# Will this change to a Trainium2 kernel pass its check?

The kernel runs 3 model parts in a row (llama1b, internvit, internlm) on the 8 cores of one Trainium2 chip. It is written with Tile and Bass and kept as a source tree under src/, which a build step joins into one file. The check builds it, runs it in the instruction-level simulator with the race detector on, and compares the outputs with a reference. The source before the change passes.

## The change

~~~diff
--- a/src/common/stream.py
+++ b/src/common/stream.py
@@ -12,7 +12,7 @@
     region: str | None = None
 class Stream:
     def __init__(self, ctx, loads):
-        self.ctx, self.todo, self.here, self.gate = ctx, list(loads), {}, None
+        self.ctx, self.todo, self.here, self.begun, self.gate = ctx, list(loads), {}, set(), None
     def _start(self):
         load = self.todo.pop(0)
         a = load.parts[0][0].shape[1]
@@ -30,8 +30,9 @@
                     after(self.ctx.tc, dma, self.gate, "weights behind an exchange")
                     self.gate = None
         self.here[load.name] = view
+        self.begun.add(load.name)
     def fetch(self, name):
-        while name not in self.here:
+        while name not in self.begun:
             self._start()
     def hold(self, until, inst):
         self.fetch(until)
@@ -42,4 +43,6 @@
 def row_tiles(w, first=0, count=None):
     v = w.rearrange("(t p) n -> p t n", p=P)
     return v if count is None else v[:, :, first : first + count]
+def block(name, w, col, k, region=None):
+    return Load(name, [(row_tiles(w, 512 * col, 512)[:, 8 * k : 8 * k + 8, :], 0)], region=region)
 
--- a/src/internlm/mlp.py
+++ b/src/internlm/mlp.py
@@ -23,32 +23,33 @@
 def hidden(ctx, h, sq, r):
     nc, tile = ctx.nc, ctx.arena.tile
     hid = tile("m.hid", [P, FT, T], BF16)
-    row = r[:].unsqueeze(1).to_broadcast([P, 2, T])
-    for i in range(FT // 2):
+    for i in range(FT // 4):
         bank = {}
         for name in ("gate", "up"):
-            w = ctx.stream.take(f"m.{name}{i}")
-            bank[name] = ctx.arena.bank("m.ffn", [P, 2 * T], F32)[:, : 2 * T].rearrange("p (f t) -> p f t", f=2)
-            for f in range(2):
-                first = accumulate(nc, bank[name][:, f, :], ((w[:, k, f * P : (f + 1) * P], h[:, k, :]) for k in range(DT)))
-            if i == 0 and name == "gate":
-                ctx.stream.hold("m.up3", first)
-                ctx.stream.fetch("m.down3")
-                scale(ctx, sq, r)
-                tables.silu(nc)
-        g, s, sr = (tile("m." + n, [P, 2, T], F32) for n in ("g", "s", "sr"))
-        nc.vector.tensor_tensor(g[:], bank["gate"], row, OP.mult)
-        nc.scalar.activation(s[:], g[:], FN.Silu)
-        nc.vector.tensor_tensor(sr[:], s[:], row, OP.mult)
-        nc.vector.tensor_tensor(hid[:, 2 * i : 2 * i + 2, :], bank["up"], sr[:], OP.mult)
+            w = [ctx.stream.take(f"m.{name}{i}{k}") for k in range(2)]
+            bank[name] = ctx.arena.bank("m.ffn", [P, 4 * T], F32)[:, : 4 * T].rearrange("p (f t) -> p f t", f=4)
+            for f in range(4):
+                accumulate(nc, bank[name][:, f, :], ((w[k // 8][:, k % 8, f * P : (f + 1) * P], h[:, k, :]) for k in range(DT)))
+                if i + f == 0 and name == "gate":
+                    scale(ctx, sq, r)
+                    tables.silu(nc)
+        for a in range(0, 4, 2):
+            g, s, sr = (tile("m." + n, [P, 2, T], F32) for n in ("g", "s", "sr"))
+            row = r[:].unsqueeze(1).to_broadcast([P, 2, T])
+            nc.vector.tensor_tensor(g[:], bank["gate"][:, a : a + 2, :], row, OP.mult)
+            nc.scalar.activation(s[:], g[:], FN.Silu)
+            nc.vector.tensor_tensor(sr[:], s[:], row, OP.mult)
+            nc.vector.tensor_tensor(hid[:, 4 * i + a : 4 * i + a + 2, :], bank["up"][:, a : a + 2, :], sr[:], OP.mult)
     return hid
 def down(ctx, hid, half, part):
     nc = ctx.nc
     for i in range(2):
         w = ctx.stream.take(f"m.down{2 * half + i}")
         bank = ctx.arena.bank("m.down", [P, 4 * T], F32)[:, : 4 * T].rearrange("p (d t) -> p d t", d=4)
-        for d in range(4):
-            accumulate(nc, bank[:, d, :], ((w[:, f, d * P : (d + 1) * P], hid[:, f, :]) for f in range(FT)))
+        for fs in (range(FT - 4), range(FT - 4, FT)):
+            for d in range(4):
+                for f in fs:
+                    nc.tensor.matmul(bank[:, d, :], w[:, f, d * P : (d + 1) * P], hid[:, f, :], start=f + d == 0, stop=f + d == FT + 2)
         out = part[:, :, 4 * i : 4 * i + 4, :].rearrange("p s d t -> p d s t")
         (nc.scalar.copy if i else nc.vector.tensor_copy)(out, bank.rearrange("p d (s t) -> p d s t", s=8))
 def total(ctx, got, own, out):
--- a/src/internlm/plan.py
+++ b/src/internlm/plan.py
@@ -1,35 +1,32 @@
 from src.common.arena import Region
 from src.common.kinds import MESH
 from src.common.plan import Plan
-from src.common.stream import Load, row_tiles
+from src.common.stream import block
 from src.internlm.config import D, DT, FT, HALF_DT, HIDDEN, OWN, T
 SHARDS = {"internlm_w_gate": (None, MESH), "internlm_w_up": (None, MESH), "internlm_w_down": (MESH, None)}
 VECTORS = ["internlm_g_m"]
 def loads(ins):
     w = lambda name: ins["internlm_w_" + name]
-    for i in range(HIDDEN // 256):
-        for name in ("gate", "up"):
-            yield Load(f"m.{name}{i}", [(row_tiles(w(name), 256 * i, 256), 0)])
-    yield from (down(ins, i) for i in range(2, D // 512))
-def down(ins, i, region=None):
-    return Load(f"m.down{i}", [(row_tiles(ins["internlm_w_down"], 512 * i, 512), 0)], region=region)
+    for i in range(HIDDEN // 512):
+        yield from (block(f"m.{name}{i}{k}", w(name), i, k) for k in range(2) for name in ("gate", "up"))
+    yield from (block(f"m.down{i}", w("down"), i, 0) for i in range(2, D // 512))
 def ahead(ins):
-    yield from (down(ins, i, "m.wdown") for i in range(2))
+    yield from (block(f"m.down{i}", ins["internlm_w_down"], i, 0, region="m.wdown") for i in range(2))
 REGIONS = [
     Region("m.wdown", 2 * FT * 512, "l.ffn", "m.down", 2),
     Region("m.y", 2 * HALF_DT * T, "v.down", "m.ffn"),
     Region("m.h", 2 * DT * T, "m.ffn", "m.ffn"),
     Region("m.sq", 2 * HALF_DT * T, "m.ffn", "m.ffn"),
     Region("m.r", 4 * T, "m.ffn", "m.ffn"),
-    Region("m.g", 4 * 2 * T, "m.ffn", "m.ffn", 2),
-    Region("m.s", 4 * 2 * T, "m.ffn", "m.ffn", 2),
-    Region("m.sr", 4 * 2 * T, "m.ffn", "m.ffn", 2),
+    Region("m.g", 4 * 4 * T, "m.ffn", "m.ffn", 2),
+    Region("m.s", 4 * 4 * T, "m.ffn", "m.ffn", 2),
+    Region("m.sr", 4 * 4 * T, "m.ffn", "m.ffn", 2),
     Region("m.hid", 2 * FT * T, "m.ffn", "m.down"),
     Region("m.part", 2 * HALF_DT * T, "m.down", "m.down", 2),
     Region("m.got", 2 * HALF_DT * T, "m.down", "m.down", 2),
     Region("m.out", 2 * DT * OWN, "m.down", "m.down"),
     Region("m.row", 2 * D, "m.down", "m.down"),
 ]
-BANKS = {"m.sum": (6, 1, 1), "m.ffn": (0, 6, 1), "m.down": (0, 4, 1), "m.total": (4, 2, 1), "m.turn": (6, 2, 1)}
+BANKS = {"m.sum": (6, 1, 1), "m.ffn": (0, 4, 1), "m.down": (4, 2, 1), "m.total": (0, 2, 1), "m.turn": (6, 2, 1)}
 PLAN = Plan(SHARDS, VECTORS, loads, REGIONS, BANKS, ahead)
 
--- a/src/internvit/attention.py
+++ b/src/internvit/attention.py
@@ -1,12 +1,13 @@
 from src.common import softmax
 from src.common.kinds import BF16, F32, OP, P
 from src.common.order import run, steps, weave
+from src.common.tokens import OWN_VIT
 from src.internvit.config import HALF, HD, HEADS, SCALE, T, TILES
 class Attention:
     def __init__(self, ctx, heads):
         tile = ctx.arena.tile
         self.ctx, self.heads = ctx, heads
-        self.mix = tile("v.mix", [P, T], BF16)
+        self.mix, self.mixes_in = tile("v.mix", [P, T], BF16), tile("v.mixes", [P, 8, OWN_VIT], BF16)
         self.m = [tile("v.mm", [P, TILES], BF16) for _ in range(HEADS)]
     def maxes(self, h):
         ctx, hd = self.ctx, self.heads
@@ -29,6 +30,11 @@
             softmax.sums(ctx, mixed, tmp[:], rs[:], slice(0, HALF))
             ctx.nc.vector.tensor_tensor(self.mix[h * HD : (h + 1) * HD, cols], mixed[:HD, :HALF], rs[:], OP.mult)
     def run(self, fill):
+        with self.ctx.exchange.block([self.mixes_in[:]]) as block:
+            self.order(fill)
+            block.scatter(self.mixes_in[:], self.mix[:].rearrange("p (s t) -> p s t", s=8), expected_ns=3000)
+        return self.mixes_in
+    def order(self, fill):
         first, second = self.maxes(0), self.maxes(1)
         steps(first, 2)
         self.heads.turn_values()
@@ -45,5 +51,4 @@
             steps(last, 4)
             f()
         run(last)
-        return self.mix
 
--- a/src/internvit/mlp.py
+++ b/src/internvit/mlp.py
@@ -12,13 +12,13 @@
                 owners, bank = slice(4 * half, 4 * half + 4), banks[2 * f + half][:, :HALF]
                 for d in range(CT):
                     k = c * CT + d
-                    nc.tensor.matmul(bank, w[:, k, f * P : (f + 1) * P], hall[c][:, owners, d, :], start=k == 0, stop=k == DT - 1)
+                    last = nc.tensor.matmul(bank, w[:, k, f * P : (f + 1) * P], hall[c][:, owners, d, :], start=k == 0, stop=k == DT - 1)
                 if c == 0:
                     continue
                 pre = bank.rearrange("p (s t) -> p s t", s=4)
                 for out, cols in zip(hid, (slice(0, SEEN), slice(SEEN, OWN_VIT))):
                     nc.scalar.activation(out[:, f, owners, :], pre[:, :, cols], FN.Gelu_apprx_tanh, bias=bias[:, f : f + 1])
-    return [h[:].rearrange("p f s t -> p f (s t)") for h in hid]
+    return [h[:].rearrange("p f s t -> p f (s t)") for h in hid], last
 class Down:
     def __init__(self, ctx, w, xd):
         self.ctx, self.w, self.xd = ctx, w, xd
--- a/src/internvit/stages.py
+++ b/src/internvit/stages.py
@@ -21,19 +21,17 @@
         project = self.heads.project(own.tiles(self.hall), prep.w_qkv, prep.b_qkv)
         steps(project, 6)
         ctx.stream.hold("v.down", next(project))
-        ctx.stream.fetch("m.up3")
+        ctx.stream.fetch("m.gate11")
         fill = [prep.up, *late]
         run(project)
         first()
-        self.mix = Attention(ctx, self.heads).run(fill)
+        self.mixes = Attention(ctx, self.heads).run(fill)
         self.xb = own.with_bias(ctx, "v.xb", self.x, prep.bo)
     def project(self):
         ctx = self.ctx
-        mixes = ctx.arena.tile("v.mixes", [P, 8, OWN_VIT], BF16)
         self.hall2 = own.halls(ctx, "v.hall2")
-        with ctx.exchange.block([mixes[:], *(t[:] for t in self.hall2)], sems=3) as block:
-            block.scatter(mixes[:], self.mix[:].rearrange("p (s t) -> p s t", s=8), expected_ns=3000)
-            self.x1, norm = own.project(ctx, mixes, self.xb)
+        with ctx.exchange.block([t[:] for t in self.hall2], sems=2) as block:
+            self.x1, norm = own.project(ctx, self.mixes, self.xb)
             norm.center(self.x1)
             norm.spread()
             own.send(ctx, block, norm, self.hall2)
@@ -41,7 +39,9 @@
     def hidden(self):
         ctx = self.ctx
         self.xd = own.with_bias(ctx, "v.xd", self.x1, self.prep.bdown)
-        (self.hid_seen, self.hid_rest) = mlp.hidden(ctx, own.tiles(self.hall2), self.prep.w_up, self.prep.b_up)
+        (self.hid_seen, self.hid_rest), landed = mlp.hidden(ctx, own.tiles(self.hall2), self.prep.w_up, self.prep.b_up)
+        ctx.stream.hold("m.gate11", landed)
+        ctx.stream.fetch("m.down3")
         tables.exp(ctx.nc)
     def seen(self, every):
         ctx, tile = self.ctx, self.ctx.arena.tile
--- a/src/llama1b/attend.py
+++ b/src/llama1b/attend.py
@@ -17,58 +17,67 @@
     def more_loads(self):
         for i in range(2, TILES):
             self.fr.load(i)
-            self.ctx.stream.fetch(f"l.o{2 * i - 3}")
+            self.ctx.stream.fetch(f"l.o{i - 2}1")
         self.xo = front.own_rows(self.ctx)
-        self.ctx.stream.fetch("l.up1")
+        self.ctx.stream.fetch("l.up01")
     def project(self, i):
         fr = self.fr
         yield from fr.project(i)
-        self.qk[i] = self.rope.turned(fr.bank[i], i, fr.r[i])
-        self.att.values(i, fr.bank[i], fr.r[i])
+        rows = fr.rows.pop(i)
+        self.att.values(i, rows)
+        self.qk[i] = self.rope.turned(rows, i)
+        yield
     def run(self):
-        fr, att = self.fr, self.att
-        fr.turn_a(0)
-        fr.turn_b(0)
-        fr.weights()
-        run(self.project(0))
-        fr.turn_a(1)
-        fr.turn_b(1)
-        att.arrive(0, self.qk.pop(0))
-        run(att.maxes(0))
-        run(self.project(1))
-        run(att.row(0))
-        self.ctx.vectors.turn()
-        for i in range(TILES):
-            self.step(i)
-        att.sums(TILES - 1)
-        att.spread(TILES - 1)
-        return att.mix, front.own_columns(self.ctx, self.xo)
+        fr, att, ctx = self.fr, self.att, self.ctx
+        with ctx.exchange.block([att.mixes_in[:]]) as block:
+            fr.turn_a(0)
+            fr.turn_b(0)
+            fr.stats(0)
+            fr.weights()
+            run(self.project(0))
+            fr.turn_a(1)
+            fr.turn_b(1)
+            fr.stats(1)
+            att.arrive(0, self.qk.pop(0))
+            run(att.maxes(0))
+            run(self.project(1))
+            run(att.row(0))
+            fr.stats(2)
+            ctx.vectors.turn()
+            for i in range(TILES):
+                self.step(i)
+            att.sums(TILES - 1)
+            att.spread(TILES - 1)
+            block.scatter(att.mixes_in[:], att.mix[:].rearrange("p s hp t -> p s (hp t)"), expected_ns=3000)
+        return att.mixes_in, front.own_columns(ctx, self.xo)
     def step(self, i):
         fr, att = self.fr, self.att
         mixes, ahead, two = att.mixes(i), i + 1 < TILES, i + 2 < TILES
         maxes, project = att.maxes(i + 1) if ahead else iter(()), self.project(i + 2) if two else iter(())
-        if ahead:
-            att.arrive(i + 1, self.qk.pop(i + 1))
         if two:
             fr.turn_a(i + 2)
         if i:
             att.sums(i - 1)
         steps(mixes, 2)
-        steps(maxes, 2)
+        if ahead:
+            att.arrive(i + 1, self.qk.pop(i + 1))
+        steps(maxes, 1)
+        steps(mixes, 2)
+        steps(maxes, 1)
+        if two:
+            fr.turn_b(i + 2)
         if i:
             att.spread(i - 1)
         steps(mixes, 2)
-        if two:
-            fr.turn_b(i + 2)
-        for _ in range(2):
-            steps(mixes, 2)
-            steps(project, 1)
-            steps(maxes, 1)
         steps(project, 1)
+        steps(maxes, 1)
+        steps(project, 1)
+        run(maxes)
         steps(mixes, 2)
         run(project)
-        run(maxes)
         if ahead:
             run(att.row(i + 1))
         run(mixes)
+        if i + 3 < TILES:
+            fr.stats(i + 3)
 
--- a/src/llama1b/attention.py
+++ b/src/llama1b/attention.py
@@ -14,11 +14,11 @@
         softmax.blank(nc, [*self.qs, self.k, self.k0])
         softmax.ones_row(nc, self.k)
         nc.gpsimd.memset(self.v[:, :, HD:], 1.0)
-        self.mix = tile("l.mix", [P, 8, 2, OWN], BF16)
+        self.mix, self.mixes_in = tile("l.mix", [P, 8, 2, OWN], BF16), tile("l.mixes", [P, 8, 2 * OWN], BF16)
     def q(self, i):
         return self.qs[i % 2]
-    def values(self, i, bank, r):
-        self.ctx.nc.vector.tensor_scalar(self.v[:, i, :HD], bank[:, 5 * HD : 6 * HD], r[:], None, OP.mult)
+    def values(self, i, rows):
+        self.ctx.nc.gpsimd.tensor_copy(self.v[:, i, :HD], rows[:, 5 * HD : 6 * HD])
     def arrive(self, i, qk):
         ctx, nc = self.ctx, self.ctx.nc
         turns = ctx.arena.bank("l.arrive", [P, N + P], BF16)
--- a/src/llama1b/front.py
+++ b/src/llama1b/front.py
@@ -8,7 +8,7 @@
 HT = DT // 2
 class Front:
     def __init__(self, ctx):
-        self.ctx, self.x, self.xT, self.r, self.bank = ctx, {}, {}, {}, {}
+        self.ctx, self.x, self.xT, self.r, self.rows = ctx, {}, {}, {}, {}
         self.w = self.gain = None
     def load(self, i):
         self.x[i] = x = self.ctx.arena.tile("l.x", [P, D], BF16)
@@ -24,22 +24,26 @@
         g = self.gain[:, :HT].unsqueeze(2).to_broadcast([P, HT, P])
         nc.vector.tensor_tensor(xT[:, :HT, :], bank[:].rearrange("p (d t) -> p d t", d=HT), g, OP.mult)
     def turn_b(self, i):
-        ctx, nc, tile, x = self.ctx, self.ctx.nc, self.ctx.arena.tile, self.x.pop(i)
+        ctx, x = self.ctx, self.x[i]
         bank = ctx.arena.bank("l.turn", [P, HT * P], BF16)
         turn(ctx, bank, [x[:, (HT + b) * P : (HT + b + 1) * P] for b in range(HT)])
-        nc.scalar.copy(self.xT[i][:, HT:, :], bank[:].rearrange("p (d t) -> p d t", d=HT))
+        ctx.nc.scalar.copy(self.xT[i][:, HT:, :], bank[:].rearrange("p (d t) -> p d t", d=HT))
+    def stats(self, i):
+        nc, tile, x = self.ctx.nc, self.ctx.arena.tile, self.x[i]
         ss, sq = tile("l.ss", [P, 1], F32), tile("l.xsq", [P, D], BF16)
         self.r[i] = r = tile("l.r", [P, 1], F32)
         nc.scalar.activation(sq[:], x[:], FN.Square, accum_out=ss[:])
         rsqrt(nc, r[:], ss[:], D, EPS)
     def project(self, i):
         ctx = self.ctx
-        self.bank[i] = bank = ctx.arena.bank("l.proj", [P, 384], F32)
+        bank = ctx.arena.bank("l.proj", [P, 384], F32)
         xT = self.xT.pop(i)
         for k in range(DT):
             ctx.nc.tensor.matmul(bank[:, :384], xT[:, k, :], self.w[:, k, :], start=k == 0, stop=k == DT - 1)
-            if k % 4 == 3:
+            if k % 4 == 3 and k < DT - 1:
                 yield
+        self.rows[i] = rows = ctx.arena.tile("l.rows", [P, 384], BF16)
+        ctx.nc.scalar.mul(rows[:], bank[:, :384], self.r.pop(i)[:])
 def own_rows(ctx):
     xo = ctx.arena.tile("l.xo", [OWN, D], BF16)
     for place, n, first in RUNS:
--- a/src/llama1b/mlp.py
+++ b/src/llama1b/mlp.py
@@ -7,22 +7,23 @@
     hid = arena.tile("l.hid", [P, FT, T], BF16)
     r = rall[:].rearrange("p s t -> p (s t)")
     for f in range(0, FT, 2):
-        w = {name: ctx.stream.take(f"l.{name}{f // 2}") for name in ("gate", "up")}
+        if f % 4 == 0:
+            w = {(name, k): ctx.stream.take(f"l.{name}{f // 4}{k}") for k in range(2) for name in ("gate", "up")}
         units = [(name, i) for i in range(2) for name in ("gate", "up")]
         banks = {u: [arena.bank("l.ffn", [P, HALF], F32) for _ in range(2)] for u in units}
-        def fill(unit, ks):
+        def fill(unit, ks, f=f):
             name, i = unit
             for k in ks:
                 for half in range(2):
                     moving = hall[k // CT][:, 4 * half : 4 * half + 4, k % CT, :]
-                    nc.tensor.matmul(banks[unit][half][:, :HALF], w[name][:, k, i * P : (i + 1) * P], moving, start=k == 0, stop=k == DT - 1)
+                    nc.tensor.matmul(banks[unit][half][:, :HALF], w[name, k // 8][:, k % 8, (f % 4 + i) * P : (f % 4 + i + 1) * P], moving, start=k == 0, stop=k == DT - 1)
         for ks in [range(c * CT, (c + 1) * CT) for c in range(CHUNKS)] if f == 0 else [range(DT)]:
             for unit in units:
                 fill(unit, ks)
                 if ks[-1] == DT - 1 and unit[0] == "up":
                     last = evacuate(ctx, hid, f + unit[1], banks["gate", unit[1]], banks[unit], r)
         if f == 0:
-            ctx.stream.hold("l.up1", last)
+            ctx.stream.hold("l.up01", last)
             ctx.stream.fetch("v.down")
     return hid
 def evacuate(ctx, hid, f, gate, up, r):
--- a/src/llama1b/own.py
+++ b/src/llama1b/own.py
@@ -3,21 +3,20 @@
 from src.common.own import project_own
 from src.common.tokens import OWN
 from src.llama1b.config import CHUNKS, CT, D, DT, EPS
-def run(ctx, mix, xoT, gain):
+def run(ctx, mixes, xoT, gain):
     nc, tile = ctx.nc, ctx.arena.tile
-    mixes = tile("l.mixes", [P, 8, 2 * OWN], BF16)
     x1, sq = tile("l.x1", [P, DT, OWN], F32), tile("l.sq", [P, DT, OWN], BF16)
     h = [tile("l.h", [P, CT, OWN], BF16) for _ in range(CHUNKS)]
     hall = [tile("l.hall", [P, 8, CT * OWN], BF16) for _ in range(CHUNKS)]
     r, rall = tile("l.r1", [P, OWN], F32), tile("l.rall", [P, 8, OWN], F32)
     slots = {}
     def lhs(d, k):
-        if d // 2 not in slots:
-            slots[d // 2] = ctx.stream.take(f"l.o{d // 2}")
-        return slots[d // 2][:, k, (d % 2) * P : (d % 2 + 1) * P]
+        at = d // 4, k // 8
+        if at not in slots:
+            slots[at] = ctx.stream.take(f"l.o{at[0]}{at[1]}")
+        return slots[at][:, k % 8, (d % 4) * P : (d % 4 + 1) * P]
     rhs = lambda k: mixes[:, k // 2, (k % 2) * OWN : (k % 2 + 1) * OWN]
-    with ctx.exchange.block([mixes[:], *(t[:] for t in hall), rall[:]], sems=CHUNKS + 2) as block:
-        block.scatter(mixes[:], mix[:].rearrange("p s hp t -> p s (hp t)"), expected_ns=3000)
+    with ctx.exchange.block([*(t[:] for t in hall), rall[:]], sems=CHUNKS + 1) as block:
         def done(d, n, bank):
             c, cols = d // CT, slice(d, d + n)
             nc.vector.tensor_tensor(x1[:, cols, :], bank, xoT[:, cols, :], OP.add)
--- a/src/llama1b/plan.py
+++ b/src/llama1b/plan.py
@@ -1,7 +1,7 @@
 from src.common.arena import Region
 from src.common.kinds import MESH
 from src.common.plan import Plan
-from src.common.stream import Load, row_tiles
+from src.common.stream import Load, block, row_tiles
 from src.common.tokens import OWN
 from src.llama1b.config import CHUNKS, CT, D, DT, FT, HALF, HIDDEN, QT, T, TILES
 SHARDS = {
@@ -16,13 +16,12 @@
 def loads(ins):
     w = lambda name: ins["llama1b_" + name]
     yield Load("l.qkv", [(row_tiles(w("w_q")), 0), (row_tiles(w("w_k")), 256), (row_tiles(w("w_v")), 320)], cuts=2, beside=True, region="l.wqkv")
-    for i in range(D // 256):
-        yield Load(f"l.o{i}", [(row_tiles(w("w_o"), 256 * i, 256), 0)])
-    for i in range(HIDDEN // 256):
-        yield Load(f"l.gate{i}", [(row_tiles(w("w_gate"), 256 * i, 256), 0)])
-        yield Load(f"l.up{i}", [(row_tiles(w("w_up"), 256 * i, 256), 0)])
     for i in range(D // 512):
-        yield Load(f"l.down{i}", [(row_tiles(w("w_down"), 512 * i, 512), 0)])
+        yield from (block(f"l.o{i}{k}", w("w_o"), i, k) for k in range(2))
+    for i in range(HIDDEN // 512):
+        yield from (block(f"l.{name}{i}{k}", w("w_" + name), i, k) for k in range(2) for name in ("gate", "up"))
+    for i in range(D // 512):
+        yield block(f"l.down{i}", w("w_down"), i, 0)
 REGIONS = [
     Region("l.wqkv", 2 * DT * 384, "start", "l.qkv"),
     Region("l.x", 2 * D, "start", "l.qkv", 3),
@@ -31,9 +30,9 @@
     Region("l.r", 4, "start", "l.qkv", TILES),
     Region("l.xT", 2 * D, "start", "l.qkv", 2),
     Region("l.angles", 2 * TILES * 96, "start", "l.qkv"),
-    Region("l.turned", 4 * 96, "l.qkv", "l.qkv", 2),
-    Region("l.ra", 4 * 320, "l.qkv", "l.qkv", 2),
-    Region("l.rb", 4 * 320, "l.qkv", "l.qkv", 2),
+    Region("l.rows", 2 * 384, "l.qkv", "l.qkv", 2),
+    Region("l.ra", 2 * 320, "l.qkv", "l.qkv", 2),
+    Region("l.rb", 2 * 320, "l.qkv", "l.qkv", 2),
     Region("l.qk", 2 * 320, "l.qkv", "l.qkv", 2),
     Region("l.q", 2 * 512, "start", "l.qkv", 2),
     Region("l.k", 2 * T, "start", "l.qkv"),
@@ -44,8 +43,8 @@
     Region("l.p", 2 * 512, "l.qkv", "l.qkv", 3),
     Region("l.ls", 4 * 512, "l.qkv", "l.qkv", 2),
     Region("l.rs", 4 * 512, "l.qkv", "l.qkv", 2),
-    Region("l.mix", 2 * 8 * 192, "l.qkv", "l.own"),
-    Region("l.mixes", 2 * 8 * 192, "l.qkv", "l.own"),
+    Region("l.mix", 2 * 8 * 192, "start", "l.own"),
+    Region("l.mixes", 2 * 8 * 192, "start", "l.own"),
     Region("l.xo", 2 * D, "start", "l.qkv"),
     Region("l.xoT", 2 * DT * OWN, "l.qkv", "l.own"),
     Region("l.x1", 4 * DT * OWN, "l.own", "v.own"),
@@ -60,8 +59,8 @@
     Region("l.hid", 2 * FT * T, "l.ffn", "l.down"),
     Region("l.part", 2 * QT * T, "l.down", "v.qkv", 2),
     Region("l.got", 2 * QT * T, "l.down", "v.qkv", 4),
-    Region("l.y", 2 * DT * OWN, "l.down", "v.own"),
-    Region("l.yrow", D, "v.qkv", "v.ffn", 2),
+    Region("l.y", 2 * DT * OWN, "l.down", "v.down"),
+    Region("l.yrow", D, "v.qkv", "v.down", 2),
 ]
 BANKS = {
     "l.turn": (0, 1, 1),
--- a/src/llama1b/rope.py
+++ b/src/llama1b/rope.py
@@ -1,4 +1,4 @@
-from src.common.kinds import BF16, F32, OP, P
+from src.common.kinds import BF16, OP, P
 from src.llama1b.config import GROUP_HEADS, HD, TILES
 HEADS = GROUP_HEADS + 1
 HALF = HD // 2
@@ -11,18 +11,17 @@
             nc.scalar.dma_start(out=self.table[:, :, i, :], in_=ctx.ins["llama1b_" + name].rearrange("(i p) e -> p i e", p=P))
     def negate(self):
         self.ctx.nc.gpsimd.tensor_scalar(self.table[:, :, 1, :], self.table[:, :, 2, :], -1.0, None, OP.mult)
-    def turned(self, bank, i, r):
+    def turned(self, rows, i):
         nc, tile = self.ctx.nc, self.ctx.arena.tile
-        t = tile("l.turned", [P, 3, HALF], F32)
-        nc.gpsimd.tensor_scalar(t[:], self.table[:, i, :, :], r[:], None, OP.mult)
-        v = bank[:, : HEADS * HD].rearrange("p (h s e) -> p h s e", h=HEADS, s=2)
-        straight, crossed = tile("l.ra", [P, HEADS, 2, HALF], F32), tile("l.rb", [P, HEADS, 2, HALF], F32)
+        t = self.table[:, i, :, :]
+        v = rows[:, : HEADS * HD].rearrange("p (h s e) -> p h s e", h=HEADS, s=2)
+        straight, crossed = tile("l.ra", [P, HEADS, 2, HALF], BF16), tile("l.rb", [P, HEADS, 2, HALF], BF16)
         cos = t[:, 0:1, :].unsqueeze(1).to_broadcast([P, HEADS, 2, HALF])
         nc.vector.tensor_tensor(straight[:], v, cos, OP.mult)
         for s in range(2):
             sin = t[:, 1 + s : 2 + s, :].to_broadcast([P, HEADS, HALF])
             nc.vector.tensor_tensor(crossed[:, :, s, :], v[:, :, 1 - s, :], sin, OP.mult)
         out = tile("l.qk", [P, HEADS, HD], BF16)
-        nc.gpsimd.tensor_tensor(out[:].rearrange("p h (s e) -> p h s e", s=2), straight[:], crossed[:], OP.add)
+        nc.vector.tensor_tensor(out[:].rearrange("p h (s e) -> p h s e", s=2), straight[:], crossed[:], OP.add)
         return out
 
--- a/src/schedule.py
+++ b/src/schedule.py
@@ -71,8 +71,8 @@
         hand_over(ctx, leave, vit)
         vit.attend(lambda: leave.deliver(0), [lambda: leave.add(2), lambda: leave.add(3)])
         vit.project()
+        vit.hidden()
         leave.deliver(1)
-        vit.hidden()
         every = internlm.inputs_tile(ctx)
         own = vit.seen(every)
         internlm.finish(ctx, internlm.hidden(ctx, every), own, vit.deliver)
~~~

## Review

The change moves exchanges, stream loads, PSUM banks and regions. The question here is how src/common/stream.py places a load, which slots it uses and how take, fetch and hold interact with the gate.

~~~text
$ cat -n src/common/stream.py | sed -n '1,60p'
1	from dataclasses import dataclass
2	from src.common.kinds import BF16, P
3	from src.common.order import after
4	SLOT = 8192
5	SLOTS = 12
6	@dataclass(frozen=True)
7	class Load:
8	    name: str
9	    parts: list
10	    cuts: int = 1
11	    beside: bool = False
12	    region: str | None = None
13	class Stream:
14	    def __init__(self, ctx, loads):
15	        self.ctx, self.todo, self.here, self.gate = ctx, list(loads), {}, None
16	    def _start(self):
17	        load = self.todo.pop(0)
18	        a = load.parts[0][0].shape[1]
19	        b = max(at + src.shape[2] for src, at in load.parts)
20	        arena = self.ctx.arena
21	        slot = arena.tile(load.region, [P, a * b], BF16) if load.region else arena.ring("weights", [P, SLOT // 2], BF16, SLOTS)
22	        view = slot[:, : a * b].rearrange("p (a b) -> p a b", a=a)
23	        nc, n = self.ctx.nc, a // load.cuts
24	        for c in range(load.cuts):
25	            for i, (src, at) in enumerate(load.parts):
26	                queue = nc.gpsimd if load.beside and i else nc.sync
27	                k = slice(c * n, (c + 1) * n)
28	                dma = queue.dma_start(out=view[:, k, at : at + src.shape[2]], in_=src[:, k, :])
29	                if self.gate is not None:
30	                    after(self.ctx.tc, dma, self.gate, "weights behind an exchange")
31	                    self.gate = None
32	        self.here[load.name] = view
33	    def fetch(self, name):
34	        while name not in self.here:
35	            self._start()
36	    def hold(self, until, inst):
37	        self.fetch(until)
38	        self.gate = inst
39	    def take(self, name):
40	        self.fetch(name)
41	        return self.here.pop(name)
42	def row_tiles(w, first=0, count=None):
43	    v = w.rearrange("(t p) n -> p t n", p=P)
44	    return v if count is None else v[:, :, first : first + count]
~~~

stream.py shows one ordered list, a ring of 12 slots of 8192 bytes and a one-shot gate. This read asks how arena.py places regions, the ring and PSUM banks.

~~~text
$ cat -n src/common/arena.py | sed -n '1,55p'
1	from dataclasses import dataclass
2	from math import prod
3	from concourse import bass
4	from src.common.kinds import BANK, SIZE
5	SBUF_BYTES = 207 * 1024
6	ALIGN = 64
7	@dataclass(frozen=True)
8	class Region:
9	    name: str
10	    bytes: int
11	    first: str
12	    last: str
13	    slots: int = 1
14	    @property
15	    def whole(self):
16	        return -(-self.bytes // ALIGN) * ALIGN * self.slots
17	def place(regions, stages, low):
18	    when = {r.name: (stages.index(r.first), stages.index(r.last)) for r in regions}
19	    meet = lambda a, b: when[a][0] <= when[b][1] and when[b][0] <= when[a][1]
20	    span = lambda r: when[r.name][1] - when[r.name][0]
21	    orders = (lambda r: (when[r.name][0], -r.whole), lambda r: (-span(r), -r.whole), lambda r: (-r.whole * (span(r) + 1), r.name))
22	    def fill(order):
23	        at = {}
24	        for r in sorted(regions, key=order):
25	            spot = low
26	            for a, b in sorted((at[q.name], at[q.name] + q.whole) for q in regions if q.name in at and meet(q.name, r.name)):
27	                if spot + r.whole <= a:
28	                    break
29	                spot = max(spot, b)
30	            at[r.name] = spot
31	        return max(at[r.name] + r.whole for r in regions), at
32	    need, at = min((fill(order) for order in orders), key=lambda x: x[0])
33	    assert need <= SBUF_BYTES, f"{need} bytes a partition of {SBUF_BYTES}"
34	    return at
35	class Arena:
36	    def __init__(self, tc, stack, regions, banks, stages, low):
37	        self.sbuf = stack.enter_context(tc.tile_pool(name="sbuf", bufs=1))
38	        self.psum = stack.enter_context(tc.tile_pool(name="psum", bufs=1, space=bass.MemoryType.PSUM))
39	        self.regions = {r.name: r for r in regions}
40	        self.at = place(regions, stages, low)
41	        self.banks = banks
42	        self.low = low
43	    def tile(self, name, shape, dtype):
44	        r = self.regions[name]
45	        assert prod(shape[1:]) * SIZE[dtype] <= r.bytes, f"{name}: {shape}"
46	        return self.sbuf.tile(list(shape), dtype, tag=name, name=name.replace(".", "_"), bufs=r.slots, offset=self.at[name])
47	    def ring(self, name, shape, dtype, slots):
48	        assert prod(shape[1:]) * SIZE[dtype] * slots <= self.low
49	        return self.sbuf.tile(list(shape), dtype, tag=name, name=name, bufs=slots, offset=0)
50	    def bank(self, name, shape, dtype):
51	        first, slots, wide = self.banks[name]
52	        assert prod(shape[1:]) * SIZE[dtype] <= BANK * wide and first + slots * wide <= 8, name
53	        padded = [shape[0], BANK * wide // SIZE[dtype]]
54	        t = self.psum.tile(padded, dtype, tag=name, name=name.replace(".", "_"), bufs=slots, offset=first * BANK)
55	        return t
~~~

arena.py lines 17 to 34 place a region by its first and last stage and 43 to 55 pass fixed offsets. This read of src/schedule.py asks for the stage list and the order of all calls.

~~~text
$ cat -n src/schedule.py | sed -n '1,78p'
1	from itertools import chain
2	from src.common import consts, tables, vectors
3	from src.common.arena import Arena
4	from src.common.consts import Consts
5	from src.common.ctx import Ctx
6	from src.common.exchange import Exchange
7	from src.common.kinds import ACT, DVE, PE, POOL, SP
8	from src.common.order import run, steps
9	from src.common.stream import SLOT, SLOTS, Stream
10	from src.common.vectors import Vectors
11	from src.internlm import stages as internlm
12	from src.internlm.plan import PLAN as INTERNLM
13	from src.internvit import own as vit_own
14	from src.internvit.plan import PLAN as INTERNVIT
15	from src.internvit.stages import Vit
16	from src.llama1b import stages as llama1b
17	from src.llama1b.plan import PLAN as LLAMA1B
18	STAGES = "start l.qkv l.own l.ffn l.down v.qkv v.own v.ffn v.down m.ffn m.down end".split()
19	PLANS = [LLAMA1B, INTERNVIT, INTERNLM]
20	def shards():
21	    return {name: spec for plan in PLANS for name, spec in plan.shards.items()}
22	def services(tc, stack, ins, outs):
23	    regions = consts.regions("start", "end") + vectors.regions("vec", "start", "l.qkv", "end") + vectors.regions("first", "start", "start", "l.qkv")
24	    regions += list(chain(*(p.regions for p in PLANS)))
25	    banks = {"vec": (2, 1, 1)} | {k: v for p in PLANS for k, v in p.banks.items()}
26	    ctx = Ctx(tc, ins, outs)
27	    ctx.arena = Arena(tc, stack, regions, banks, STAGES, low=SLOT * SLOTS)
28	    ctx.stream = Stream(ctx, chain(LLAMA1B.loads(ins), INTERNLM.ahead(ins), INTERNVIT.loads(ins), INTERNLM.loads(ins)))
29	    ctx.exchange = Exchange(tc)
30	    ctx.pid = tc.nc.sync.partition_id()
31	    return ctx
32	def hand_over(ctx, leave, vit):
33	    tables.exp(ctx.nc)
34	    vit.prep.qkv()
35	    vit.enter(leave.y)
36	    with ctx.exchange.block([*leave.outs(), *(t[:] for t in vit.hall)], sems=6) as block:
37	        run(leave.quarter(0))
38	        leave.send(block, 0)
39	        second = leave.quarter(1)
40	        steps(second, 6)
41	        leave.add(0)
42	        steps(second, 1)
43	        vit.norm.mean(vit.x, 0)
44	        run(second)
45	        leave.send(block, 1)
46	        third, fourth = leave.quarter(2), leave.quarter(3)
47	        steps(third, 6)
48	        leave.add(1)
49	        steps(third, 1)
50	        vit.norm.mean(vit.x, 1)
51	        vit.norm.center(vit.x)
52	        run(third)
53	        steps(fourth, 1)
54	        vit.norm.spread()
55	        vit_own.send(ctx, block, vit.norm, vit.hall)
56	        leave.send(block, 2)
57	        run(fourth)
58	        leave.send(block, 3)
59	def run_all(tc, stack, ins, outs):
60	    ctx = services(tc, stack, ins, outs)
61	    nc = tc.nc
62	    with tc.manual_schedule(engines={PE, ACT, DVE, POOL, SP}):
63	        tables.exp(nc)
64	        first = Vectors(ctx, "first", ["llama1b_g_a"], nc.scalar)
65	        first.load()
66	        ctx.consts = Consts(ctx)
67	        ctx.vectors = Vectors(ctx, "vec", list(chain(*(p.vectors for p in PLANS))), nc.sync)
68	        attend = llama1b.begin(ctx, first)
69	        leave = llama1b.run(ctx, attend)
70	        vit = Vit(ctx)
71	        hand_over(ctx, leave, vit)
72	        vit.attend(lambda: leave.deliver(0), [lambda: leave.add(2), lambda: leave.add(3)])
73	        vit.project()
74	        leave.deliver(1)
75	        vit.hidden()
76	        every = internlm.inputs_tile(ctx)
77	        own = vit.seen(every)
78	        internlm.finish(ctx, internlm.hidden(ctx, every), own, vit.deliver)
~~~

This read of src/common/exchange.py asks how a block counts and waits on its semaphores.

~~~text
$ cat -n src/common/exchange.py | sed -n '1,41p'
1	from contextlib import contextmanager
2	from src.common.kinds import GROUP, OP
3	class Block:
4	    def __init__(self, cc, shared_ins):
5	        self.cc, self.shared_ins, self.free = cc, list(shared_ins), list(cc.sems)
6	    def _send(self, out, src, expected_ns, **form):
7	        landed = self.free.pop(0)
8	        inc = self.cc.remote_dma_broadcast_einops(out, src, remote_sem=landed, **form)
9	        return self.cc.wait_inc(landed, inc, acquire=[out], acquire_for_writing=self.shared_ins, expected_ns=expected_ns)
10	    def gather(self, out, src, expected_ns=None):
11	        return self._send(out, src, expected_ns, repeat="R p n -> S p R n")
12	    def gather_rows(self, out, src, expected_ns=None):
13	        return self._send(out, src, expected_ns, repeat="R p n -> S (R p) n")
14	    def scatter(self, out, src, expected_ns=None):
15	        return self._send(out, src, expected_ns, rearrange="R p S n -> S p R n")
16	    def scatter_rows(self, out, src, rows, expected_ns=None):
17	        return self._send(out, src, expected_ns, rearrange="R (S p) n -> S (R p) n", sizes={"p": rows})
18	    def reduce(self, out, src, expected_ns=None):
19	        return self._send(out, src, expected_ns, reduce="R p S n -> S p n", op=OP.add)
20	class Exchange:
21	    def __init__(self, tc):
22	        self.tc = tc
23	    @contextmanager
24	    def block(self, outs, ins=(), sems=1, stream=None):
25	        with self.tc.collective(replica_groups=GROUP, shared_outs=list(outs), shared_ins=list(ins), sems=sems, stream=stream) as cc:
26	            yield Block(cc, ins)
27	    def gather(self, out, src, **kw):
28	        with self.block([out]) as b:
29	            b.gather(out, src, **kw)
30	    def gather_rows(self, out, src, **kw):
31	        with self.block([out]) as b:
32	            b.gather_rows(out, src, **kw)
33	    def scatter(self, out, src, **kw):
34	        with self.block([out]) as b:
35	            b.scatter(out, src, **kw)
36	    def scatter_rows(self, out, src, rows, **kw):
37	        with self.block([out]) as b:
38	            b.scatter_rows(out, src, rows, **kw)
39	    def reduce(self, out, src, stream=None, **kw):
40	        with self.block([out], [src], stream=stream) as b:
41	            b.reduce(out, src, **kw)
~~~

exchange.py lines 6 to 26 delegate the waits and barriers to tc.collective and cc.wait_inc. This read of src/internvit/plan.py asks which v loads take ring slots and which v regions and banks exist.

~~~text
$ cat -n src/internvit/plan.py | sed -n '1,70p'
1	from src.common import norms
2	from src.common.arena import Region
3	from src.common.kinds import MESH
4	from src.common.plan import Plan
5	from src.common.stream import Load, row_tiles
6	from src.common.tokens import OWN_VIT, REST, SEEN
7	from src.internvit.config import CT, D, DT, FT, HALF, HEADS, T, TILES
8	SHARDS = {"internvit_" + name: (None, MESH) for name in ("w_q", "w_k", "w_v", "w_up")}
9	SHARDS |= {"internvit_" + name: (MESH,) for name in ("b_q", "b_k", "b_v", "b_up")}
10	SHARDS |= {"internvit_w_down": (MESH, None)}
11	VECTORS = ["internvit_" + name for name in ("b_q", "b_k", "b_v", "g_a", "b_a", "b_o", "ls_a", "g_m", "b_m", "b_up", "b_down", "ls_m")]
12	def loads(ins):
13	    w = lambda name: ins["internvit_" + name]
14	    yield Load("v.qkv", [(row_tiles(w(f"w_{name}")), 128 * i) for i, name in enumerate("qkv")])
15	    for i in range(2):
16	        yield Load(f"v.o{i}", [(row_tiles(w("w_o"), 512 * i, 512), 0)])
17	    yield Load("v.up", [(row_tiles(w("w_up")), 0)])
18	    yield Load("v.down", [(row_tiles(w("w_down")), 0)])
19	REGIONS = [
20	    Region("v.bqkv", 4 * 3, "l.down", "v.qkv"),
21	    Region("v.bup", 4 * FT, "l.down", "v.ffn"),
22	    Region("v.bo", 4 * DT, "l.down", "v.own"),
23	    Region("v.bdown", 4 * DT, "l.down", "v.down"),
24	    Region("v.h", 2 * CT * OWN_VIT, "l.down", "v.ffn", 2),
25	    Region("v.hall", 2 * CT * T, "l.down", "v.qkv", 2),
26	    Region("v.hall2", 2 * CT * T, "v.own", "v.ffn", 2),
27	    Region("v.xb", 4 * DT * OWN_VIT, "v.qkv", "v.own"),
28	    Region("v.q", 2 * T, "l.ffn", "v.qkv", HEADS),
29	    Region("v.k", 2 * T, "l.ffn", "v.qkv", HEADS),
30	    Region("v.k0", 2 * T, "l.ffn", "v.qkv", HEADS),
31	    Region("v.v", 2 * 128 * TILES, "l.ffn", "v.qkv", HEADS),
32	    Region("v.vT", 2 * T, "v.qkv", "v.qkv"),
33	    Region("v.m", 2 * 2 * TILES, "v.qkv", "v.qkv", HEADS),
34	    Region("v.mm", 2 * TILES, "v.qkv", "v.qkv", HEADS),
35	    Region("v.p", 2 * HALF, "v.qkv", "v.qkv", 3),
36	    Region("v.ls", 4 * HALF, "v.qkv", "v.qkv", 2),
37	    Region("v.rs", 4 * HALF, "v.qkv", "v.qkv", 2),
38	    Region("v.mix", 2 * T, "v.qkv", "v.own"),
39	    Region("v.mixes", 2 * T, "v.qkv", "v.own"),
40	    Region("v.x1", 4 * DT * OWN_VIT, "v.own", "v.down"),
41	    Region("v.x1b", 2 * DT * OWN_VIT, "v.own", "v.own"),
42	    *norms.regions("v.n", DT, OWN_VIT, "l.down", "v.own"),
43	    Region("v.hids", 2 * FT * 8 * SEEN, "v.ffn", "v.down"),
44	    Region("v.hidr", 2 * FT * 8 * REST, "v.ffn", "v.down"),
45	    Region("v.xd", 4 * DT * OWN_VIT, "v.ffn", "m.down"),
46	    Region("v.seen", 2 * DT * 8 * SEEN, "v.down", "v.down"),
47	    Region("v.seengot", 2 * DT * 8 * SEEN, "v.down", "v.down"),
48	    Region("v.part", 2 * DT * 8 * REST, "v.down", "m.ffn"),
49	    Region("v.sum", 2 * DT * REST, "v.down", "m.down"),
50	    Region("v.yf", 4 * DT * REST, "v.down", "m.down"),
51	    Region("v.y", 2 * DT * OWN_VIT, "v.down", "m.down"),
52	    Region("v.ys", 2 * DT * SEEN, "v.down", "m.down"),
53	    Region("v.yrow", 2 * D, "m.ffn", "m.down"),
54	]
55	BANKS = {
56	    "v.fold": (7, 1, 1),
57	    "v.n.sum": (6, 2, 1),
58	    "v.proj": (0, 6, 1),
59	    "v.max": (0, 3, 1),
60	    "v.row": (3, 1, 1),
61	    "v.scores": (4, 2, 1),
62	    "v.mixed": (6, 2, 1),
63	    "v.own": (0, 2, 1),
64	    "v.ffn": (0, 8, 1),
65	    "v.seen": (0, 2, 1),
66	    "v.rest": (2, 4, 1),
67	    "v.add": (6, 1, 1),
68	    "v.turn": (7, 1, 1),
69	}
70	PLAN = Plan(SHARDS, VECTORS, loads, REGIONS, BANKS)
~~~

v.qkv, v.o0, v.o1, v.up and v.down take ring slots. The new down() in src/internlm/mlp.py raises start only where f + d is 0. The question is where docs/ states what the start flag does to the rest of a PSUM bank.

~~~text
$ grep -rnE 'start=(True|False)|zero region|has.written|pending.zero|accumulation group' docs
(library or docs, not printed)
~~~

The PSUM page (docs/trainium-docs/memories/02-psum.md) says start=True clears the written bits, not the data, over the 2 KiB bank in the 32-partition quadrants written; groups in disjoint columns may share one start if it is on the first matmul issued there, as in down(). The changed source of src/llama1b/plan.py must be worked through for overlaps of live tiles; what are its regions, stages and banks before the change?

~~~text
$ cat -n src/llama1b/plan.py | sed -n '1,80p'
1	from src.common.arena import Region
2	from src.common.kinds import MESH
3	from src.common.plan import Plan
4	from src.common.stream import Load, row_tiles
5	from src.common.tokens import OWN
6	from src.llama1b.config import CHUNKS, CT, D, DT, FT, HALF, HIDDEN, QT, T, TILES
7	SHARDS = {
8	    "llama1b_w_q": (None, MESH),
9	    "llama1b_w_k": (None, MESH),
10	    "llama1b_w_v": (None, MESH),
11	    "llama1b_w_gate": (None, MESH),
12	    "llama1b_w_up": (None, MESH),
13	    "llama1b_w_down": (MESH, None),
14	}
15	VECTORS = ["llama1b_g_m"]
16	def loads(ins):
17	    w = lambda name: ins["llama1b_" + name]
18	    yield Load("l.qkv", [(row_tiles(w("w_q")), 0), (row_tiles(w("w_k")), 256), (row_tiles(w("w_v")), 320)], cuts=2, beside=True, region="l.wqkv")
19	    for i in range(D // 256):
20	        yield Load(f"l.o{i}", [(row_tiles(w("w_o"), 256 * i, 256), 0)])
21	    for i in range(HIDDEN // 256):
22	        yield Load(f"l.gate{i}", [(row_tiles(w("w_gate"), 256 * i, 256), 0)])
23	        yield Load(f"l.up{i}", [(row_tiles(w("w_up"), 256 * i, 256), 0)])
24	    for i in range(D // 512):
25	        yield Load(f"l.down{i}", [(row_tiles(w("w_down"), 512 * i, 512), 0)])
26	REGIONS = [
27	    Region("l.wqkv", 2 * DT * 384, "start", "l.qkv"),
28	    Region("l.x", 2 * D, "start", "l.qkv", 3),
29	    Region("l.xsq", 2 * D, "start", "l.qkv"),
30	    Region("l.ss", 4, "start", "l.qkv", 2),
31	    Region("l.r", 4, "start", "l.qkv", TILES),
32	    Region("l.xT", 2 * D, "start", "l.qkv", 2),
33	    Region("l.angles", 2 * TILES * 96, "start", "l.qkv"),
34	    Region("l.turned", 4 * 96, "l.qkv", "l.qkv", 2),
35	    Region("l.ra", 4 * 320, "l.qkv", "l.qkv", 2),
36	    Region("l.rb", 4 * 320, "l.qkv", "l.qkv", 2),
37	    Region("l.qk", 2 * 320, "l.qkv", "l.qkv", 2),
38	    Region("l.q", 2 * 512, "start", "l.qkv", 2),
39	    Region("l.k", 2 * T, "start", "l.qkv"),
40	    Region("l.k0", 2 * T, "start", "l.qkv"),
41	    Region("l.v", 2 * 128 * TILES, "start", "l.qkv"),
42	    Region("l.m", 2 * 8, "l.qkv", "l.qkv", 2),
43	    Region("l.mm", 2 * 4, "l.qkv", "l.qkv", 2),
44	    Region("l.p", 2 * 512, "l.qkv", "l.qkv", 3),
45	    Region("l.ls", 4 * 512, "l.qkv", "l.qkv", 2),
46	    Region("l.rs", 4 * 512, "l.qkv", "l.qkv", 2),
47	    Region("l.mix", 2 * 8 * 192, "l.qkv", "l.own"),
48	    Region("l.mixes", 2 * 8 * 192, "l.qkv", "l.own"),
49	    Region("l.xo", 2 * D, "start", "l.qkv"),
50	    Region("l.xoT", 2 * DT * OWN, "l.qkv", "l.own"),
51	    Region("l.x1", 4 * DT * OWN, "l.own", "v.own"),
52	    Region("l.sq", 2 * DT * OWN, "l.own", "l.own"),
53	    Region("l.h", 2 * CT * OWN, "l.own", "l.ffn", CHUNKS),
54	    Region("l.hall", 2 * CT * T, "l.own", "l.ffn", CHUNKS),
55	    Region("l.r1", 4 * OWN, "l.own", "l.ffn"),
56	    Region("l.rall", 4 * T, "l.own", "l.ffn"),
57	    Region("l.g", 4 * HALF, "l.ffn", "l.ffn", 2),
58	    Region("l.s", 4 * HALF, "l.ffn", "l.ffn", 2),
59	    Region("l.sr", 4 * HALF, "l.ffn", "l.ffn", 2),
60	    Region("l.hid", 2 * FT * T, "l.ffn", "l.down"),
61	    Region("l.part", 2 * QT * T, "l.down", "v.qkv", 2),
62	    Region("l.got", 2 * QT * T, "l.down", "v.qkv", 4),
63	    Region("l.y", 2 * DT * OWN, "l.down", "v.own"),
64	    Region("l.yrow", D, "v.qkv", "v.ffn", 2),
65	]
66	BANKS = {
67	    "l.turn": (0, 1, 1),
68	    "l.row": (0, 1, 1),
69	    "l.proj": (1, 1, 1),
70	    "l.arrive": (1, 1, 1),
71	    "l.mixed": (2, 2, 1),
72	    "l.max": (4, 2, 1),
73	    "l.scores": (6, 2, 1),
74	    "l.own": (0, 4, 1),
75	    "l.n.sum": (4, 1, 1),
76	    "l.ffn": (0, 8, 1),
77	    "l.down": (0, 5, 1),
78	    "l.total": (5, 1, 1),
79	    "l.total_late": (3, 1, 1),
80	    "l.yturn": (3, 1, 1),
~~~

l.y and l.yrow now last until v.down. Which tiles does src/llama1b/leave.py use in deliver and add?

~~~text
$ cat -n src/llama1b/leave.py | sed -n '1,35p'
1	from src.common import output
2	from src.common.kinds import BF16, F32, OP, P
3	from src.common.matmul import add_up
4	from src.common.order import run, steps
5	from src.common.tokens import OWN, RUNS
6	from src.llama1b import mlp
7	from src.llama1b.config import D, DT, QT
8	class Leave:
9	    def __init__(self, ctx, x1, hid):
10	        tile = ctx.arena.tile
11	        self.ctx, self.x1, self.hid = ctx, x1, hid
12	        self.y = tile("l.y", [P, DT, OWN], BF16)
13	        self.part = {}
14	        self.got = [tile("l.got", [P, 8, QT * OWN], BF16) for _ in range(4)]
15	    def outs(self):
16	        return [t[:] for t in self.got]
17	    def quarter(self, q):
18	        self.part[q] = self.ctx.arena.tile("l.part", [P, 8, QT, OWN], BF16)
19	        return mlp.down(self.ctx, self.hid, q, self.part[q])
20	    def source(self, q):
21	        return self.part[q][:].rearrange("p s d t -> p s (d t)")
22	    def send(self, block, q):
23	        block.scatter(self.got[q][:], self.source(q), expected_ns=9000)
24	    def add(self, q):
25	        bank = self.ctx.arena.bank("l.total" if q < 2 else "l.total_late", [P, QT * OWN], F32)[:, : QT * OWN]
26	        add_up(self.ctx, bank, self.got[q])
27	        self.residual(slice(q * QT, (q + 1) * QT), bank)
28	    def residual(self, d, total):
29	        total = total.rearrange("p (d t) -> p d t", t=OWN)
30	        self.ctx.nc.vector.tensor_tensor(self.y[:, d, :], total, self.x1[:, d, :], OP.add)
31	    def deliver(self, half):
32	        ctx, n = self.ctx, D // 2
33	        row = ctx.arena.tile("l.yrow", [OWN, n], BF16)
34	        output.rows(ctx, "l.yturn", row, self.y[:, half * 2 * QT : (half + 1) * 2 * QT, :])
35	        output.deliver(ctx, f"y0_rows{half}", ctx.outs[0][:, half * n : (half + 1) * n], row[:], RUNS, f"out{half}")
~~~

The order of the vit phases decides which tiles are live. What does src/internvit/stages.py allocate in enter, attend, project, hidden, seen and deliver?

~~~text
$ cat -n src/internvit/stages.py | sed -n '1,68p'
1	from src.common import output, tables
2	from src.common.kinds import BF16, P
3	from src.common.norms import LayerNorm
4	from src.common.order import run, steps
5	from src.common.tokens import FIRST, OWN_VIT, REST, SEEN
6	from src.internvit import mlp, own
7	from src.internvit.attention import Attention
8	from src.internvit.config import D, DT, EPS, T
9	from src.internvit.heads import Heads
10	from src.internvit.prepare import Prepared
11	class Vit:
12	    def __init__(self, ctx):
13	        self.ctx = ctx
14	        self.prep, self.heads = Prepared(ctx), Heads(ctx)
15	    def enter(self, y):
16	        self.x = y[:, :DT, FIRST:]
17	        self.norm = LayerNorm(self.ctx, "v.n", DT, OWN_VIT, D, EPS)
18	        self.hall = own.halls(self.ctx, "v.hall")
19	    def attend(self, first, late):
20	        ctx, prep = self.ctx, self.prep
21	        project = self.heads.project(own.tiles(self.hall), prep.w_qkv, prep.b_qkv)
22	        steps(project, 6)
23	        ctx.stream.hold("v.down", next(project))
24	        ctx.stream.fetch("m.up3")
25	        fill = [prep.up, *late]
26	        run(project)
27	        first()
28	        self.mix = Attention(ctx, self.heads).run(fill)
29	        self.xb = own.with_bias(ctx, "v.xb", self.x, prep.bo)
30	    def project(self):
31	        ctx = self.ctx
32	        mixes = ctx.arena.tile("v.mixes", [P, 8, OWN_VIT], BF16)
33	        self.hall2 = own.halls(ctx, "v.hall2")
34	        with ctx.exchange.block([mixes[:], *(t[:] for t in self.hall2)], sems=3) as block:
35	            block.scatter(mixes[:], self.mix[:].rearrange("p (s t) -> p s t", s=8), expected_ns=3000)
36	            self.x1, norm = own.project(ctx, mixes, self.xb)
37	            norm.center(self.x1)
38	            norm.spread()
39	            own.send(ctx, block, norm, self.hall2)
40	        tables.gelu(ctx.nc)
41	    def hidden(self):
42	        ctx = self.ctx
43	        self.xd = own.with_bias(ctx, "v.xd", self.x1, self.prep.bdown)
44	        (self.hid_seen, self.hid_rest) = mlp.hidden(ctx, own.tiles(self.hall2), self.prep.w_up, self.prep.b_up)
45	        tables.exp(ctx.nc)
46	    def seen(self, every):
47	        ctx, tile = self.ctx, self.ctx.arena.tile
48	        self.down = down = mlp.Down(ctx, ctx.stream.take("v.down"), self.xd)
49	        part, got = tile("v.seen", [P, 8, DT, SEEN], BF16), tile("v.seengot", [P, 8, DT * SEEN], BF16)
50	        self.part = tile("v.part", [P, 8, DT, REST], BF16)
51	        rest = down.rest(self.hid_rest, self.part)
52	        with ctx.exchange.block([got[:], every[:]], sems=2) as block:
53	            down.seen(self.hid_seen, part)
54	            block.scatter(got[:], part[:].rearrange("p s d t -> p s (d t)"), expected_ns=3500)
55	            steps(rest, 7)
56	            down.seen_total(got)
57	            ys = tile("v.ys", [P, DT, SEEN], BF16)
58	            ctx.nc.scalar.copy(ys[:], down.y[:, :, :SEEN])
59	            block.gather(every[:], ys[:].rearrange("p d t -> p (d t)"), expected_ns=3500)
60	            run(rest)
61	        down.send_rest(self.part)
62	        return ys
63	    def deliver(self):
64	        ctx = self.ctx
65	        self.down.rest_total()
66	        yrow = ctx.arena.tile("v.yrow", [OWN_VIT, D], BF16)
67	        output.rows(ctx, "v.turn", yrow, self.down.y)
68	        output.deliver(ctx, "y1_rows", ctx.outs[1], yrow[:], [(0, SEEN, 0), (SEEN, REST, 8 * SEEN)])
~~~

Ring order closes: v.qkv replaces gate00 and SP reaches it behind gate1 and down loads; slot totals stay equal, 1 plus CHUNKS+1 for CHUNKS+2. What do the maxes, row, mixes, sums and spread steps of src/llama1b/attention.py allocate?

~~~text
$ cat -n src/llama1b/attention.py | sed -n '1,63p'
1	from src.common import softmax
2	from src.common.kinds import BF16, F32, OP, P
3	from src.common.matmul import turn
4	from src.common.tokens import OWN, pieces
5	from src.llama1b.config import GROUP_HEADS, HD, SCALE, T, TILES
6	N = GROUP_HEADS * P
7	class Attention:
8	    def __init__(self, ctx):
9	        nc, tile = ctx.nc, ctx.arena.tile
10	        self.ctx, self.m, self.mixed, self.rs = ctx, {}, {}, {}
11	        self.qs = [tile("l.q", [P, N], BF16) for _ in range(2)]
12	        self.k, self.k0 = tile("l.k", [P, T], BF16), tile("l.k0", [P, T], BF16)
13	        self.v = tile("l.v", [P, TILES, P], BF16)
14	        softmax.blank(nc, [*self.qs, self.k, self.k0])
15	        softmax.ones_row(nc, self.k)
16	        nc.gpsimd.memset(self.v[:, :, HD:], 1.0)
17	        self.mix = tile("l.mix", [P, 8, 2, OWN], BF16)
18	    def q(self, i):
19	        return self.qs[i % 2]
20	    def values(self, i, bank, r):
21	        self.ctx.nc.vector.tensor_scalar(self.v[:, i, :HD], bank[:, 5 * HD : 6 * HD], r[:], None, OP.mult)
22	    def arrive(self, i, qk):
23	        ctx, nc = self.ctx, self.ctx.nc
24	        turns = ctx.arena.bank("l.arrive", [P, N + P], BF16)
25	        turn(ctx, turns, [qk[:, h, :] for h in range(GROUP_HEADS + 1)])
26	        cols = slice(i * P, (i + 1) * P)
27	        nc.vector.tensor_copy(self.k0[:HD, cols], turns[:HD, N : N + P])
28	        nc.vector.tensor_copy(self.q(i)[:HD, :], turns[:HD, :N])
29	        nc.gpsimd.tensor_copy(self.k[:HD, cols], self.k0[:HD, cols])
30	    def maxes(self, i):
31	        ctx, nc = self.ctx, self.ctx.nc
32	        n = (i + 1) * P
33	        part = ctx.arena.tile("l.m", [P, GROUP_HEADS, 2], BF16)
34	        for h in range(GROUP_HEADS):
35	            softmax.true_max(ctx, "l.max", part[:, h, :], self.q(i)[:, h * P : (h + 1) * P], self.k0[:, :n], ctx.consts.behind_t[:])
36	            yield
37	        self.m[i] = part[:, :, 0]
38	        if n > softmax.WIDE:
39	            m = ctx.arena.tile("l.mm", [P, GROUP_HEADS], BF16)
40	            nc.vector.tensor_tensor(m[:], part[:, :, 0], part[:, :, 1], OP.max)
41	            self.m[i] = m[:]
42	    def row(self, i):
43	        softmax.max_row(self.ctx, self.ctx.arena.bank("l.row", [P, 512], F32), self.q(i)[HD : HD + 1, :], self.m.pop(i))
44	        yield
45	    def mixes(self, i):
46	        ctx = self.ctx
47	        q = self.q(i)
48	        self.mixed[i] = mixed = ctx.arena.bank("l.mixed", [P, N], F32)
49	        behind = ctx.consts.behind_k[:].unsqueeze(1).to_broadcast([P, GROUP_HEADS, P])
50	        score = lambda bank, j: softmax.scores(ctx, bank, q[:], self.k[:, j * P : (j + 1) * P], behind if j == i else None)
51	        yield from softmax.blocks(ctx, "l.scores", "l.p", N, list(range(i + 1)), mixed, score, lambda j: self.v[:, j, :], SCALE)
52	    def sums(self, i):
53	        tile = self.ctx.arena.tile
54	        tmp, self.rs[i] = tile("l.ls", [HD, N], F32), tile("l.rs", [HD, N], F32)
55	        softmax.sums(self.ctx, self.mixed[i], tmp[:], self.rs[i][:], slice(0, N))
56	    def spread(self, i):
57	        nc, mixed, rs = self.ctx.nc, self.mixed.pop(i), self.rs.pop(i)
58	        pairs = lambda t, odd, a, n: t[:HD, :N].rearrange("e (hp odd t) -> e hp odd t", hp=2, odd=2)[:, :, odd, a : a + n]
59	        for a, cores, n, s, j in pieces(i * P, P):
60	            for odd in range(2):
61	                out = self.mix[odd * HD : (odd + 1) * HD, s : s + cores, :, j : j + n].rearrange("e s hp t -> e hp s t")
62	                split = lambda t: pairs(t, odd, a, cores * n).rearrange("e hp (s t) -> e hp s t", s=cores)
63	                nc.vector.tensor_tensor(out, split(mixed), split(rs), OP.mult)
~~~

down raises start once and stop once. Does src/common/output.py place a DMA or collective that deliver(1) moves behind the gated weights?

~~~text
$ cat -n src/common/output.py | sed -n '1,13p'
1	from src.common import rank0
2	from src.common.kinds import BF16, P
3	def rows(ctx, bank_name, out, y):
4	    tiles, tokens = y.shape[1:]
5	    for a in range(0, tiles, 8):
6	        n = min(8, tiles - a)
7	        bank = ctx.arena.bank(bank_name, [P, n * P], BF16)
8	        for i in range(n):
9	            ctx.nc.tensor.transpose(bank[:tokens, i * P : (i + 1) * P], y[:, a + i, :], ctx.consts.ident[:])
10	        (ctx.nc.vector.tensor_copy if a else ctx.nc.scalar.copy)(out[:, a * P : (a + n) * P], bank[:tokens, : n * P])
11	def deliver(ctx, name, out, src, runs, stream="out"):
12	    every = rank0.collect(ctx, name, src, stream)
13	    rank0.store(ctx, out, every, src.shape[0], runs)
~~~

The question is what src/common/rank0.py collects and stores, on which queue and bytes, now that deliver(1) runs after vit.hidden.

~~~text
$ cat -n src/common/rank0.py | sed -n '1,28p'
1	from concourse.replica_groups import get_cc_xor_peer_info
2	from src.common.kinds import BF16, CORES, GROUP, POOL
3	ARMS = 128
4	def collect(ctx, name, src, stream):
5	    tc, (tokens, d) = ctx.tc, src.shape
6	    every = tc.nc.dram_tensor(name, [CORES * tokens, d], BF16)
7	    with tc.collective(replica_groups=GROUP, shared_outs=[every[:, :]], sems=1, stream=stream, alternate_barrier_sems=True) as cc:
8	        (landed,) = cc.sems
9	        for arm in tc.SwitchCoreId([POOL], n=ARMS):
10	            rank = arm.logical % CORES
11	            to = get_cc_xor_peer_info(arm.logical, rank, node_id_4=arm.node_id_4)
12	            cc.remote_dma(
13	                every[rank * tokens : (rank + 1) * tokens, :],
14	                src,
15	                remote_sem=landed,
16	                pid=to.peer_pid,
17	                routing_id=to.peer_routing_id,
18	                dma_engine_mask=to.peer_dma_mask,
19	            )
20	            if rank == 0:
21	                inc = sum(get_cc_xor_peer_info(arm.logical ^ r, r, node_id_4=arm.node_id_4).peer_dma_mask.bit_count() for r in range(CORES))
22	                cc.wait_inc(landed, inc, acquire=[every[:, :]])
23	    return every
24	def store(ctx, out, every, tokens, runs):
25	    by_core = every[:, :].rearrange("(s j) d -> s j d", s=CORES)
26	    for place, n, row in runs:
27	        rows = out[row : row + CORES * n, :].rearrange("(s j) d -> s j d", s=CORES)
28	        ctx.nc.sync.dma_start(out=rows, in_=by_core[:, place : place + n, :], cond=ctx.pid == 0)
~~~

rank0.py lines 7 to 28 put deliver in its own stream and its store on nc.sync, behind weights whose gate is an earlier vit.hidden matmul; no cycle shows. The placement total and the BF16 tolerance stay open. What does the check say?

## Verdict

1. The change makes weight blocks 512 columns wide, opens the two mixes exchanges before attention, moves rope to BF16, and moves statistics, banks and deliver(1).
2. Early peer writes: l.mixes and l.mix now start in "start", so place() keeps them apart from every tile of the early block; v.mixes already spans v.qkv to v.own. No exchange opens inside either block. Slots requested stay 1 plus CHUNKS+1, and 1 plus 2.
3. Ring: 20 llama loads, then 5 vit loads. v.qkv replaces gate00, whose reads continue at f=2; SP reaches it after gate1x, and the reads need nothing behind it. m.gate11 replaces l.down3; m.up11 replaces v.qkv, m.down2 and m.down3 replace v.o0 and v.o1, last used before the gate in vit.hidden. No cycle.
4. l.proj and l.arrive share bank 1, but arrive comes before project starts and after the former one ended.
5. internlm down: start at f=d=0 clears the bank bits once, other columns overwrite, and stop is the last matmul. m.down (4,5) lies apart from m.ffn (0-3) and m.total (0,1).
6. deliver(1): l.y and l.yrow last until v.down; its store follows weights gated by an earlier matmul.
7. Still open: BF16 rounding in rope and the fit of regions in SBUF, both likely harmless. The early remote write weighs most and comes out ordered.

Forecast: passes.

## The check

~~~text
tile_stack_llama1b_internvit_internlm.py: 42 modules, 1509 lines
Relative error of output 0 in the simulator: 4.260e-03
Relative error of output 1 in the simulator: 5.365e-03
Relative error of output 2 in the simulator: 6.621e-03
1 passed
~~~

## What the pass rests on

The changed kernel passed with relative errors 4.260e-03, 5.365e-03 and 6.621e-03, which answers the open rounding and SBUF questions. This patch gives l.mixes a lifetime that begins only at l.own. Does the early exchange of llama1b then still find bytes of its own?

The early block in src/llama1b/attend.py declares mixes_in before attention runs. Its region in src/llama1b/plan.py keeps those bytes apart from attention tiles since it starts in "start". Starting in "l.own", place() may lay it over tiles that end in "l.qkv". Pool's ready signal must then wait for their last users, while those users need Pool copies (values, k) queued behind it; a later tile on the bytes would instead wait for l.mixes, read only in own.run. Either is a cycle.

~~~diff
--- a/src/llama1b/plan.py
+++ b/src/llama1b/plan.py
@@ -44,7 +44,7 @@
     Region("l.ls", 4 * 512, "l.qkv", "l.qkv", 2),
     Region("l.rs", 4 * 512, "l.qkv", "l.qkv", 2),
     Region("l.mix", 2 * 8 * 192, "start", "l.own"),
-    Region("l.mixes", 2 * 8 * 192, "start", "l.own"),
+    Region("l.mixes", 2 * 8 * 192, "l.own", "l.own"),
     Region("l.xo", 2 * D, "start", "l.qkv"),
     Region("l.xoT", 2 * DT * OWN, "l.qkv", "l.own"),
     Region("l.x1", 4 * DT * OWN, "l.own", "v.own"),
~~~

A deadlock at the build is likely: Tile's scheduler should find no order, with a tile slot or release waiting between l.mixes and an attention tile on the same bytes; the eight cores likely never run.

~~~text
tile_stack_llama1b_internvit_internlm.py: 42 modules, 1509 lines
E   concourse.bass_interp.DeadlockException: Deadlock detected!
E   Tile l_mixes_143 (needed by I-217, InstRemoteDMABroadcastHostgenTriggerAnt from src/common/exchange.py:25) is waiting for a slot of tag 'l.mixes' of pool 'sbuf' (bufs=1); live tiles on the bytes of that tag's free slots: l_wqkv_122.
E   Tile l_x_192 (needed by I-193, InstDMACopy from src/llama1b/front.py:15) is waiting for a slot of tag 'l.x' of pool 'sbuf' (bufs=3); all of that tag's slots are held by l_x_174, l_x_180, l_x_186.
E   If the tiles on a line above must be live at the same time, raise bufs= for their tag or give some of them another tag.
E   If tiles on the same bytes must be live at the same time, give one of them other bytes, for example with offset= or a larger ring window.
Core 0 deadlocked waiting for tile slot l_mixes_143 (space=SB, bytes=393216, tag=Some("l.mixes_sbuf_95")) in I-217
Core 0 deadlocked waiting for tile slot l_x_192 (space=SB, bytes=524288, tag=Some("l.x_sbuf_95")) in I-193
(cores stuck: [0]; every core's waits and its program are in check.log)
1 failed
~~~

## Why

The changed kernel passed. In src/llama1b/attend.py its exchange block names mixes_in before the attention steps, and src/llama1b/plan.py gives l.mixes the stages "start" to "l.own", so place() in src/common/arena.py keeps it off l.wqkv, which lasts from "start" to "l.qkv". With "l.own" as first stage, Tile's scheduler deadlocked at the build: l_mixes_143, needed by an instruction from src/common/exchange.py:25, waited for bytes held by the live l_wqkv_122, while the projections stand inside that block. That run bears out this lifetime alone; the runs do not isolate v.mixes, the weight ring, the PSUM banks or the later deliver(1).

In these runs, the version whose l.mixes region covered the stage where its block opened held, and the one whose region began after that stage failed.

Read before the verdict: src/common/stream.py:1-60, src/common/arena.py:1-55, src/schedule.py:1-78, src/common/exchange.py:1-41, src/internvit/plan.py:1-70, src/llama1b/plan.py:1-80, src/llama1b/leave.py:1-35, src/internvit/stages.py:1-68, src/llama1b/attention.py:1-63, src/common/output.py:1-13, src/common/rank0.py:1-28.
